# Will this change to a Trainium2 kernel pass its check?

The kernel runs 4 model parts in a row (falcon, t5enc, olmo, t5dec) on the 8 cores of one Trainium2 chip. It is written with Tile and Bass and kept as a source tree under src/, which a build step joins into one file. The check builds it, runs it in the instruction-level simulator with the race detector on, and compares the outputs with a reference. The source before the change passes.

## The change

~~~diff
--- a/src/olmo/layer.py
+++ b/src/olmo/layer.py
@@ -28,13 +28,13 @@
         self.sc, self.pr, self.pn, self.pts, self.x2ps, self.yn = {}, {}, {}, {}, {}, {}
         self.gu, self.fs, self.own_ss, self.gu_fresh, self.ys = {}, {}, {}, set(), []
     def early(self):
-        def hidden():
+        def attention(behind):
+            self.stream(small_loads(self), together=True, name="olmo_small")
+            self.stream(qkv_loads(self), behind=behind, name="olmo_qkv")
+        def hidden(_):
             self.gate_up = gate_up_loads(self)
             self.stream(self.gate_up[:GATE_UP_EARLY], in_flight=IN_FLIGHT, name="olmo_gate_up")
-        def attention():
-            self.stream(small_loads(self), together=True, name="olmo_small")
-            self.stream(qkv_loads(self), name="olmo_qkv")
-        return attention, lambda: make_matrices(self), lambda: self.stream(o_loads(self), name="olmo_o"), hidden
+        return attention, lambda _: make_matrices(self), hidden, lambda _: self.stream(o_loads(self), name="olmo_o")
     @contextmanager
     def exchange(self, also, slots):
         landing_tiles(self)
@@ -138,7 +138,8 @@
         self.nc.scalar.preload_act_table_set("silu_and_others")
         finish_hidden(self, range(14, KD))
         for i in range(NT):
-            self.ex.broadcast("part0", self.y_own[i][:], self.ys[i][:], settle="part", **TO_OWNERS)
+            self.ex.broadcast("yown", self.y_own[i][:], self.ys[i][:], settle="part", **TO_OWNERS)
+        self.ex.arrive("yown", self.y_own, hold=True)
     def down_product(self, load_more):
         self.nc.scalar.preload_act_table_set("natural_log_exp_and_others")
         self.tile("late", [P, 4, CW], F32)
@@ -148,7 +149,7 @@
             if n == 3:
                 down(self, 0, n, (n,))
             send_partials(self, 0, n, "part0")
-        self.ex.arrive("part0", [*self.y_own, self.part_all0])
+        self.ex.arrive("part0", [self.part_all0])
         load_more(self.ex.arrived["part0"])
         for n in range(2):
             down(self, 1, n, (5 + n,))
--- a/src/olmo/plan.py
+++ b/src/olmo/plan.py
@@ -1,4 +1,4 @@
-from src.common.arena import Plan, flat
+from src.common.arena import Plan, flat, view
 from src.common.constants import mark, zero_one
 from src.common.hw import ALU, CW, D, F32, KD, N_CORES, P
 from src.common.stream import Load, by_tile, weight
@@ -9,19 +9,18 @@
     "prob0": 20, "prob1": 21, "qh0": 23, "kh0": 23.5, "qh1": 24, "kh1": 24.5,
     "x2T": 20, **{f"hT{m}": 28 + m / 2 for m in range(FT)}, "yn0": 188, "yn1": 192,
     **{f"part{i}_{n}": 188 + 4 * i + n for i in range(NT) for n in range(4)},
-    "mix_all0": 32, "mix_all1": 36, "part_all0": 76, **{f"part_all1_{n}": 91 + n for n in range(4)},
-    "y_all0": 48, "y_all1": 52.0625, "y_own0": 56.125, "y_own1": 56.65625, "ssq_all": 57.1875,
+    "mix_all0": 32, "mix_all1": 36, "y_all0": 40, "y_all1": 44.125, "y_own0": 48.25, "y_own1": 48.78125, "ssq_all": 49.5,
     "xT": 58, **{f"{name}{i}": 66 + 4 * i + n for n, name in enumerate(TABLES) for i in range(NT)},
     "wd0": 58, "wd1": 66, "wd2": 172, "wd3": 180,
     "grow": 87, "gm8": 88.5, "ang4": 89, "comb": 90, "rep8": 90.53125, "sel4": 90.78125,
-    "wo0": 40, "wo1": 44, "late": 96, "sums": 100,
+    "wo0": 91, "wo1": 80.5, "late": 96, "sums": 100,
     **{f"w{name}{n}": at + 4 * j for n, at in enumerate((116, 124, 132, 140, 96, 104)) for j, name in enumerate("gu")},
     "wg6": 148, "wu6": 156,
 }
 SHELVES = ((0, 20), (74, 76))
 PLAN = Plan(PLACES, SHELVES)
 BEHIND = {"y0": "ssq", "part0": "mix0", "part1": "mix1", "x": "ssq", ("rows", 1): "y1"}
-SLOTS = 7
+SLOTS = 8
 IN_FLIGHT = 4
 GATE_UP_EARLY = 6
 def name_slots(ex):
@@ -34,8 +33,8 @@
     s.mix_all = s.lands(*s.numbered("mix_all", NT, [P, N_CORES, H, P]))
     s.y_all = s.lands(*s.numbered("y_all", NT, [P, N_CORES, YW], F32))
     s.y_own = s.lands(*s.numbered("y_own", NT, [P, YW], F32))
-    s.lands(s.tile("part_all0", [P, N_CORES, CW]))
-    s.part_all1 = s.lands(*s.numbered("part_all1_", 4, [P, 512]))
+    s.part_all0 = view(flat(s.y_all[0]), 0, [N_CORES, CW])
+    s.part_all1 = [view(flat(s.y_all[1]), 1024 * n, [512]) for n in range(4)]
     s.x_next, s.rows1 = flat(s.mix_all[0]), flat(s.mix_all[1], keep=2)
 def attention_tiles(s):
     s.make(dict(stat=[4], rsc=[4]), F32)
--- a/src/t5enc/config.py
+++ b/src/t5enc/config.py
@@ -32,8 +32,8 @@
     A8 M3 A9 N4 P10 Y3 P11 X1 M4 A10 A11 F0.0 N5 O2 O3 M5
 """
 FEED_FORWARD = """
-    F0.1 X2 F0.2 F0.3 X3 O4 O5 X4 F0.4 X5 I0 G1 G2 L1 G3 D0 L0 D1 W0 L2 G4 W1 D2 D3 L3 W2 W3
+    F0.1 X2 F0.2 F0.3 X3 O4 O5 X4 F0.4 X5 I0 G1 L0 G2 L1 G3 D0 D1 W0 G4 W1 D2 D3 L2 W2 W3
 """
-LATE_HIDDEN = "G5"
+LATE_HIDDEN = "G5 L3"
 LATE_ROWS = ((4, 0, 256), (5, 0, 128), (5, 128, 256))
 
--- a/src/t5enc/ffn.py
+++ b/src/t5enc/ffn.py
@@ -2,11 +2,11 @@
 from src.common.handover import rows_to_owners
 from src.common.hw import CW, P, tokens
 from src.common.order import let_sync_see
-from src.common.products import accumulate, evacuate, gelu, onto_every, onto_tokens, times, times_rows
+from src.common.products import accumulate, evacuate, gelu, onto_every, times, times_rows
 from src.common.sections import gated_section
 from src.t5enc.config import HANDED, NF, NT
 from src.t5enc.oproj import ffn_columns
-from src.t5enc.plan import LATE, N_GU, N_OUT, hid_view, mix_view, out_view, slots, ssq_group, xy_view
+from src.t5enc.plan import N_GU, N_OUT, N_SEND, hid_pair, hid_slots, mix_view, out_view, slots, ssq_group, xy_view
 from src.t5enc.qkv import two_halves
 def hidden_products(e, i, j, bank):
     xy, halves = slots(xy_view(e, i)), two_halves(bank)
@@ -17,8 +17,10 @@
     return times_rows(e, two_halves(e.gu[j % N_GU]), two_halves(bank), e.rb2[i % 2][:])
 def gelu_tile(e, j):
     return gelu(e, e.gl[j % N_GU][:], e.gu[j % N_GU][:, 0:P])
+def send_buffer(e, i):
+    return e.hid[i // 2 % N_SEND]
 def multiply(e, i, j):
-    out = e.hid[i % N_GU][:, tokens(j)]
+    out = send_buffer(e, i)[:, tokens(i % 2 * NF + j)]
     return times(e, out, e.gl[j % N_GU][:], e.gu[j % N_GU][:, P : 2 * P])
 def ffn_up(e, i, j):
     bank = e.next_bank()
@@ -33,7 +35,7 @@
         s.at("products", NF): [e.w_g, e.w_u, e.xy[i]],
         s.at("scaled", NF): [*banks, rb2],
         s.at("gated", NF): [],
-        s.at("multiplied", NF): [*e.gu, *e.gl, e.hid[i % N_GU]],
+        s.at("multiplied", NF): [*e.gu, *e.gl, send_buffer(e, i)],
     }
     hooks = {}
     if i + 1 < NT:
@@ -45,20 +47,19 @@
         multiply=lambda j: multiply(e, i, j), buffers=N_GU, lag=1, hooks=hooks,
     )
 def send_hid(e, i):
-    e.spread("hid", i, hid_view(e, i), e.hid[i % N_GU][:])
+    n = i // 2
+    e.spread("hid", n, hid_pair(e, n), send_buffer(e, i)[:])
     e.nc.gpsimd.nop()
-    e.ex.covered(e.arrive("hid", i, [hid_view(e, i)]), ("hid", i))
-    e.hid_ex[i] = e.ex
+    e.ex.covered(e.arrive("hid", n, [hid_pair(e, n)]), ("hid", n))
+    e.hid_ex[n] = e.ex
 def down(e, i, lo, hi, bank=None):
     bank = bank or e.next_bank()
     for m in range(lo // P, hi // P):
         residual = [(e.xyraw[:, m, tokens(i)], e.consts.ident[:])]
         e.products(bank[:, tokens(m)], residual, first=m == lo // P, last=False, skip_group_check=True)
-    hidden = onto_tokens(slots(hid_view(e, i)), e.w_d[:, :, lo:hi], range(8 * NF))
-    accumulate(
-        e, bank[:, lo:hi], hidden, first=False, each=lambda product: e.hid_ex[i].covered(product, ("hid", i)),
-        skip_group_check=True,
-    )
+    hidden = ((hid, e.w_d[:, k, lo:hi]) for k, hid in enumerate(hid_slots(e, i)))
+    covered = lambda product: e.hid_ex[i // 2].covered(product, ("hid", i // 2))
+    accumulate(e, bank[:, lo:hi], hidden, first=False, each=covered, skip_group_check=True)
     evacuate(e, "act", e.outp[i % N_OUT][:, lo:hi], bank[:, lo:hi])
 def send_out(e, i, lo, hi):
     src = e.outp[i % N_OUT][:, lo:hi]
@@ -73,9 +74,8 @@
     e.store(e.out[i * P : (i + 1) * P, :], flat(out_view(e, i)))
     if i == NT - 1:
         return
-    seen = [hid_view(e, i)] if i < HANDED else []
-    seen.append(out_view(e, i))
+    seen = [out_view(e, i)] + [hid_pair(e, 0)] * (i == 1)
     if i == 0:
-        seen += [mix_view(e, n) for n in range(NT)] + [t[:] for t in (*e.xy[:2], *e.xy[4:], *e.ssq)]
+        seen += [mix_view(e, n) for n in range(NT)] + [t[:] for t in (*e.xy, *e.ssq)]
     let_sync_see(e, seen, one_by_one=True)
 
--- a/src/t5enc/layer.py
+++ b/src/t5enc/layer.py
@@ -15,8 +15,8 @@
 from src.t5enc.ffn import down, ffn_unit, ffn_up, send_hid, send_out, store_out
 from src.t5enc.oproj import ffn_columns, ffn_row, ffn_row_on_pool, ffn_stats, project_o, residual_t, send_xy
 from src.t5enc.plan import (
-    HID, LATE, O_BANK, PLAN, PT_BANKS, RINGS, SCRATCH, SLOTS, S_BANKS, ZONE, attention_tiles, bias_loads, down_loads,
-    exchange_tiles, first_tiles, gain_loads, hid_view, mix_view, out_view, qkv_loads, up_loads,
+    LATE, O_BANK, PLAN, PT_BANKS, RINGS, SCRATCH, SLOTS, S_BANKS, ZONE, attention_tiles, bias_loads, down_loads,
+    exchange_tiles, first_tiles, gain_loads, hid_pair, mix_view, out_view, qkv_loads, up_loads,
 )
 from src.t5enc.qkv import first_k, project_qk, project_v, row_broadcast, row_stats, scale_qk, transpose_x
 class Encoder(Layer):
@@ -46,7 +46,8 @@
         exchange_tiles(self)
         self._late_constants()
     def exchange(self):
-        self.lands(self.late_zone[:, 0 : HID], self.zone[:, ZONE // 2 - 16 :], self.scratch[:, SCRATCH // 2 - 16 :])
+        self.lands(*(mix_view(self, i) for i in range(2)))
+        self.lands(self.zone[:, ZONE // 2 - 16 :], self.scratch[:, SCRATCH // 2 - 16 :])
         self.lands(*self.xy, *self.ssq, self.own_rows)
         return self.block(SLOTS)
     def attention(self):
@@ -65,7 +66,7 @@
         run(FEED_FORWARD, steps)
         return Handed([out_view(self, i) for i in range(HANDED)], own=self.own_rows)
     def late_landings(self):
-        return [hid_view(self, NT - 1), *(out_view(self, i) for i in LATE)]
+        return [hid_pair(self, 2), *(out_view(self, i) for i in LATE)]
     def late_hidden(self, ex):
         self.ex = ex
         reload_arithmetic(self, self.colf[:, 0:1])
@@ -76,7 +77,7 @@
             down(self, i, lo, hi, self.bank(bank))
             send_out(self, i, lo, hi)
         if n == len(LATE_ROWS) - 1:
-            let_sync_see(self, [hid_view(self, i) for i in LATE], one_by_one=True)
+            let_sync_see(self, [hid_pair(self, 2)])
     def store_late_rows(self):
         for i in LATE:
             store_out(self, i)
@@ -149,7 +150,6 @@
                 ffn_stats(self, 1)
             if j == NF - 1:
                 later.pop()()
-                send_hid(self, i)
         def unit(i):
             if i == 1:
                 ffn_row(self, i)
@@ -158,7 +158,8 @@
                 ffn_stats(self, i + 1)
             if i == 2:
                 self.arrive("xy", NT - 1, [self.xy[NT - 1]], hold=True)
-            send_hid(self, i)
+            if i % 2:
+                send_hid(self, i)
             if i + 1 < NT:
                 ffn_row_on_pool(self, i + 1)
         def dn(i):
@@ -167,8 +168,8 @@
         def load_down(_):
             self.stream(down_loads(self), behind=self.ex.last_send, name="t5enc_down")
         def load(n):
-            over = {2: [self.xy[2][:], self.xy[3][:]], 3: [hid_view(self, i) for i in range(2, NT) if i not in LATE]}
-            let_sync_see(self, over.get(n, ()), one_by_one=True)
-            self.load_next[n]()
+            if n == 2:
+                let_sync_see(self, [hid_pair(self, 1)])
+            self.load_next[n](self.ex.last_send)
         return {"F": up, "G": unit, "D": dn, "W": lambda i: store_out(self, i), "L": load, "I": load_down}
 
--- a/src/t5enc/plan.py
+++ b/src/t5enc/plan.py
@@ -6,8 +6,8 @@
 N_SN, N_PB, N_PT = 2, 4, 8
 N_XY = 3
 N_GU = 3
+N_SEND = 2
 SSQ_GROUPS = ((0,), (1,), (2, 3), (4, 5))
-N_HID = 4
 N_OUT = 4
 PLACES = {
     **{f"xy{i}": 32 + 4 * i for i in range(NT)},
@@ -18,32 +18,33 @@
     "junk": 87, "mixq0": 87, "mixq1": 87.5, "mixt0": 88, "mixt1": 88.5,
     "xyp0": 89, "xyp1": 89.5, "xyp2": 90, "sq0": 90.5, "sq1": 91, "sq2": 91.5,
     "w_o": 188, "v": 196, "xres": 199.0625, "own_rows": 204.5,
-    **{f"gu{n}": 76 + 0.5 * n for n in range(N_GU)}, **{f"gl{n}": 77.5 + 0.25 * n for n in range(N_GU)},
-    **{f"rb2_{n}": 78.25 + 0.5 * n for n in range(2)}, **{f"hid{n}": 79.25 + 1.25 * n for n in range(N_GU)},
-    "outp0": 83, "outp1": 83.5, "outp2": 85, "outp3": 85.5, **{f"sst{n}": 84 + 0.5 * n for n in range(2)},
+    "hid0": 76, **{f"outp{n}": 78.5 + 0.5 * n for n in range(N_OUT)}, "hid1": 80.5,
+    **{f"gu{n}": 83 + 0.5 * n for n in range(N_GU)}, **{f"gl{n}": 84.5 + 0.25 * n for n in range(N_GU)},
+    **{f"rb2_{n}": 85.25 + 0.5 * n for n in range(2)}, **{f"sst{n}": 95 + 0.5 * n for n in range(2)},
 }
 SHELVES = ((202.0625, 204.5),)
 PLAN = Plan(PLACES, SHELVES)
 RINGS = dict(start=(3, 4, 5, 6, 7, 0, 1, 2), attention=(3,), hand_over=(4, 5, 6, 7, 3), feed_forward=range(8))
 PT_BANKS, O_BANK, S_BANKS = (0, 1), 2, (4, 6)
-ZONE, LATE_ZONE, HID, XYRAW_O = 24 * KB + 32, 23 * KB, 10 * KB, 20 * KB
+ZONE, LATE_ZONE, XYRAW_O = 24 * KB + 32, 23 * KB, 20 * KB
 SN_O = OUT_O = 0
 PB_O = SN_O + N_SN * T * 4
 PT_O = PB_O + N_PB * T * 2
 SCRATCH = PT_O + N_PT * T * 2
 LATE = (NT - 2, NT - 1)
-LATE_SLOTS = len(LATE) + 1 + 1
-SLOTS = 4 * NT + len(SSQ_GROUPS) + HANDED + 1 - len(LATE) - 1
+LATE_SLOTS = 1 + len(LATE) + 1
+SLOTS = 3 * NT + NT // 2 + len(SSQ_GROUPS) + HANDED + 1 - 1 - len(LATE)
 def slots(landed):
     return flat(landed).rearrange("p (k t) -> p k t", t=P)
 def mix_view(e, i):
-    zone, at = (e.late_zone, HID * i) if i < 2 else (e.zone, 4 * KB * (i - 2))
-    return view(zone, at, [8, 2 * P])
+    return view(e.late_zone if i < 2 else e.zone, 4 * KB * (i if i < 2 else i - 2), [8, 2 * P])
 def xy_view(e, i):
     return e.xy[i][:].rearrange("p (r c) -> p r c", r=8)
-def hid_view(e, i):
-    late, n = i % N_HID < 2, i % 2
-    return view(e.late_zone if late else e.zone, HID * n, [8, NF * P])
+def hid_pair(e, n):
+    return view(e.zone if n % 2 else e.late_zone, 0, [8, 2 * NF * P])
+def hid_slots(e, i):
+    pair = hid_pair(e, i // 2).rearrange("p r (i j t) -> p r i j t", i=2, j=NF)
+    return [pair[:, r, i % 2, j, :] for r in range(8) for j in range(NF)]
 def out_view(e, i):
     return view(e.scratch, OUT_O + 4096 * i, [8, CW])
 def ssq_group(i):
@@ -78,7 +79,7 @@
     e.tile("w_d", [P, 8 * NF, CW])
     e.gu, e.gl = e.numbered("gu", N_GU, [P, 2 * P]), e.numbered("gl", N_GU, [P, P])
     e.rb2 = e.numbered("rb2_", 2, [P, P], F32)
-    e.hid, e.outp = e.numbered("hid", N_GU, [P, NF * P]), e.numbered("outp", N_OUT, [P, CW])
+    e.hid, e.outp = e.numbered("hid", N_SEND, [P, 2 * NF * P]), e.numbered("outp", N_OUT, [P, CW])
     e.sst = e.numbered("sst", 2, [P, 8 * 32])
     e.tile("own_rows", [P, HANDED, CW])
 def gain_loads(e):
~~~

## Review

The change moves tiles in the olmo and t5enc plans and reorders loads. Which files make up src, so that the memory planner, exchange and stream code can be located?

~~~text
$ wc -l src/*
     1 src/NAME
   206 src/build.py
    83 src/common/arena.py
    35 src/common/constants.py
   158 src/common/exchange.py
    15 src/common/handover.py
    24 src/common/hw.py
    32 src/common/norms.py
    25 src/common/order.py
   131 src/common/planner.py
    75 src/common/products.py
    75 src/common/program.py
    48 src/common/routes.py
    43 src/common/sections.py
    24 src/common/softmax.py
    54 src/common/stream.py
   115 src/falcon/attention.py
    21 src/falcon/config.py
   113 src/falcon/constants.py
    67 src/falcon/layer.py
    54 src/falcon/ln1.py
    91 src/falcon/mlp.py
    70 src/falcon/oproj.py
    32 src/falcon/output.py
    24 src/falcon/plan.py
   145 src/falcon/qkv.py
     7 src/main.py
    58 src/olmo/attention.py
    25 src/olmo/config.py
    57 src/olmo/ffn.py
    49 src/olmo/final.py
   182 src/olmo/layer.py
    42 src/olmo/oproj.py
    91 src/olmo/plan.py
    69 src/olmo/qkv.py
    57 src/schedule.py
    38 src/t5dec/config.py
    97 src/t5dec/cross_attention.py
    69 src/t5dec/ffn.py
    74 src/t5dec/layer.py
    48 src/t5dec/memory.py
    48 src/t5dec/plan.py
    42 src/t5dec/project.py
   108 src/t5dec/self_attention.py
    46 src/t5enc/attention.py
    38 src/t5enc/config.py
    80 src/t5enc/ffn.py
   173 src/t5enc/layer.py
    53 src/t5enc/oproj.py
   101 src/t5enc/plan.py
    54 src/t5enc/qkv.py
  3467 total
~~~

The listing showed 51 files, with src/olmo/layer.py at 182 lines and src/schedule.py at 57. The change swaps the order of olmo early loads and passes an argument to them. How does src/schedule.py chain the early loads to t5enc?

~~~text
$ cat -n src/schedule.py | sed -n '1,57p'
1	from src.falcon.config import input_shard_spec as spec_falcon
2	from src.falcon.layer import Falcon
3	from src.olmo.config import input_shard_spec as spec_olmo
4	from src.olmo.layer import Olmo
5	from src.t5dec.config import input_shard_spec as spec_t5dec
6	from src.t5dec.layer import Decoder
7	from src.t5enc.config import input_shard_spec as spec_t5enc
8	from src.t5enc.layer import Encoder
9	from src.t5enc.plan import LATE_SLOTS
10	LAYERS = {
11	    "falcon": (Falcon, spec_falcon),
12	    "t5enc": (Encoder, spec_t5enc),
13	    "olmo": (Olmo, spec_olmo),
14	    "t5dec": (Decoder, spec_t5dec),
15	}
16	def shard_spec():
17	    return {f"{name}_{k}": v for name, (_, spec) in LAYERS.items() for k, v in spec().items()}
18	def make_layers(program, ins, outs):
19	    for (name, (layer, _)), out in zip(LAYERS.items(), outs):
20	        yield layer(program, {k.removeprefix(name + "_"): v for k, v in ins.items() if k.startswith(name + "_")}, out)
21	def run(program, ins, outs):
22	    falcon, t5enc, olmo, t5dec = make_layers(program, ins, outs)
23	    stage = program.nc.named_scope
24	    with falcon.exchange_up():
25	        falcon.attention_and_up()
26	    t5enc.load_first()
27	    with falcon.exchange_down():
28	        x = falcon.down()
29	    with stage("t5enc.start"):
30	        t5enc.start(x)
31	    with t5enc.exchange():
32	        with stage("t5enc.attention"):
33	            t5enc.attention()
34	        with stage("t5enc.feed_forward"):
35	            x = t5enc.feed_forward(*olmo.early())
36	    with olmo.exchange(t5enc.late_landings(), LATE_SLOTS):
37	        with stage("t5enc.late_hidden"):
38	            t5enc.late_hidden(olmo.ex)
39	        with stage("olmo.qkv"):
40	            olmo.qkv(x)
41	        with stage("olmo.attention"):
42	            olmo.attention(t5enc.late_rows)
43	        with stage("olmo.output_projection"):
44	            olmo.output_projection(t5enc.late_rows)
45	        with stage("olmo.hidden"):
46	            olmo.hidden(store_late=t5enc.store_late_rows, load_next=t5dec.load_first)
47	        with stage("olmo.down_product"):
48	            olmo.down_product(load_more=t5dec.load_more)
49	        with stage("olmo.final_rows"):
50	            x = olmo.final_rows(begin_next=t5dec.begin)
51	    with t5dec.exchange():
52	        with stage("t5dec.self_attention"):
53	            t5dec.self_attention(x)
54	        with stage("t5dec.cross_attention"):
55	            x2 = t5dec.cross_attention()
56	        with stage("t5dec.feed_forward"):
57	            t5dec.feed_forward(x2)
~~~

The listing also showed that src/common/exchange.py ends at line 158. What do its lines 81 to 158 say about arrivals, semaphores and the close of a block?

~~~text
$ cat -n src/common/exchange.py | sed -n '81,158p'
81	                    group.sources[rank].append(src)
82	        for arm in arms(self.tc):
83	            if plans[arm.rank]:
84	                sent = self._post(arm, name, plans[arm.rank], group)
85	                if apart:
86	                    self.tc.declare_no_dep(sent.ins, group=self._key(None), reason="it shares no bytes with them")
87	    def deliver(self, name, plan, tiles, **how):
88	        self.send(name, plan, **how)
89	        self.arrive(name, tiles)
90	    @property
91	    def last_send(self):
92	        return self.cc.last_trigger
93	    def arrive(self, name, tiles, *, rank=None, hold=False):
94	        due = self._due[name]
95	        if rank is None:
96	            assert len({*due}) == 1 and due[0], (name, due)
97	        count = due[rank or 0]
98	        marker = self.cc.wait_inc(self.slot(name), count, acquire=[t[:] for t in tiles], block_collective=hold)
99	        if rank is None:
100	            del self._due[name]
101	        self.arrived[name] = marker
102	        return marker
103	    def settle(self, name):
104	        group = self._groups[name]
105	        due, sources = group.due, group.sources
106	        group.due, group.sources = [0] * N_CORES, [[] for _ in range(N_CORES)]
107	        if len({*due}) == 1:
108	            every = []
109	            for ap in (ap for one in sources for ap in one):
110	                if not any(ap is one for one in every):
111	                    every.append(ap)
112	            if due[0]:
113	                self.cc.wait_inc(group.slot, due[0], acquire_for_writing=every, block_collective=True)
114	            return
115	        for arm in arms(self.tc):
116	            if due[arm.rank]:
117	                self.cc.wait_inc(
118	                    group.slot, due[arm.rank], acquire_for_writing=sources[arm.rank], block_collective=True
119	                )
120	    def to_rank0(
121	        self, name, tile, pieces, cuts=((0, N_CORES),), *, store=None, own=False, lanes=None, settle=None,
122	        engines=(ENG.Pool,), last=True,
123	    ):
124	        slot_of = {rank: (name, n) for n, (lo, hi) in enumerate(cuts) for rank in range(lo, hi)}
125	        lanes = lanes or [engines_to(rank, 0) for rank in range(N_CORES)]
126	        group = self._group(settle) if settle else None
127	        senders = range(0 if own else 1, N_CORES)
128	        for rank in senders:
129	            self._owe(slot_of[rank], [(0, len(pieces) * len(lanes[rank]))])
130	            for _, src in pieces if group else ():
131	                group.due[rank] += len(lanes[rank])
132	                group.sources[rank].append(src)
133	        for arm in arms(self.tc, engines):
134	            for cols, src in pieces if arm.rank in senders else ():
135	                move = (lanes[arm.rank], src, [(0, tile[:, arm.rank, cols])])
136	                self._post(arm, slot_of[arm.rank], [move], group)
137	            for n, (lo, hi) in enumerate(cuts) if arm.rank == 0 and last else ():
138	                if any(self._due.get((name, n), ())):
139	                    self.arrive((name, n), [tile[:, lo:hi, :]], rank=0)
140	                if store:
141	                    store(lo, hi)
142	        for n in range(len(cuts)) if last else ():
143	            self._due.pop((name, n), None)
144	    def close(self):
145	        for name in self._groups:
146	            self.settle(name)
147	        assert not self._due, f"never awaited: {self._due}"
148	        assert next(self._free, None) is None, "more slots than names"
149	@contextmanager
150	def opened(program, slots, landings):
151	    tc = program.tc
152	    program.blocks += 1
153	    with tc.collective(replica_groups=WHOLE_CHIP, sems=slots, shared_outs=[t[:] for t in landings]) as cc:
154	        ex = Exchange(tc, cc, program.blocks)
155	        yield ex
156	        ex.close()
157	def gather_slots(ex, name, dst, src, settle=None):
158	    ex.gather(name, flat(dst), flat(src), settle=settle, **SPREAD)
~~~

The exchange code shows that close at line 148 requires every slot to be used, and that arrive at line 98 acquires the landing tiles. The new name yown takes a slot. The change moves y_all0 and y_all1 to 40 to 48.2 KB, with part_all0 and part_all1 now views in them; hid is sent in pairs over late_zone and zone. Hazards: landings shared with tiles of t5dec, cross-core reuse of y_all. Where does t5dec place early loads?

~~~text
$ cat -n src/t5dec/plan.py | sed -n '1,48p'
1	from src.common.arena import Plan
2	from src.common.hw import CW, D, F32, KD, N_CORES, P
3	from src.common.stream import Load, as_row, weight
4	from src.t5dec.config import FL, HALF, KF, OWN_TILES, RT, S, T
5	PLACES = {
6	    "wq": 104, "wk": 112, "wv": 120, "wck": 128,
7	    "wg0": 104, "wu0": 109, "wg1": 114, "wu1": 119, **{f"cs_p{n}": 124 + 2 * n for n in range(4)},
8	    "cs_pT0": 132, "cs_pT1": 134,
9	    "wcv": 20, "wo": 87, "wcq": 58, "wco": 66, "wd4": 87, "wd5": 89.5, "cs_pT2": 60, "cs_pT3": 62,
10	    **{f"memT{n}": 172 + 4 * n for n in range(RT)}, "wd6": 172, "wd7": 174.5,
11	    **{f"{name}{n}": 177.5 + 0.5 * (3 * n + i) for n in range(5) for i, name in enumerate(("gs", "gl", "us"))},
12	    **{f"mem{n}": 136 + 4 * n for n in range(OWN_TILES)}, "wg2": 136, "wu2": 141, "wg3": 146, "wu3": 151,
13	    **{f"wd{n}": 156 + 2.5 * n for n in range(4)},
14	    "g_a_row": 84, "g_c_row": 84, "g_m_row": 84.5,
15	    "mix1_all": 0, "u1_all": 4, "mix2_all": 8, "u2_all": 12, "outg": 16, "hid_all": 74,
16	    "kT": 28, "hT": 40, "v": 44,
17	}
18	SHELVES = ((48, 58), (166, 172), (96, 104))
19	PLAN = Plan(PLACES, SHELVES, dict(units=(1, 0)))
20	SLOTS = 3 + 4 + 1 + 5 + 4 + 2 + 2
21	def landing_tiles(st):
22	    slots = [KD, T]
23	    st.make(dict(mix1_all=slots, u1_all=slots, u2_all=slots, mix2_all=[2, KD, HALF], hid_all=[KF, T]))
24	    st.tiles(("rows1", "rows2"), [N_CORES, T], F32)
25	    st.arriving = st.lands(st.mix1_all, st.u1_all, st.u2_all, st.mix2_all, st.hid_all, st.rows1, st.rows2)
26	    st.lands(*st.memT[OWN_TILES:], st.tile("outg", [P, N_CORES, CW]))
27	def attention_tiles(st):
28	    st.memT = st.numbered("memT", RT, [P, KD, P])
29	    st.make(dict(xs=[CW], kT=[2, S], v=[RT, CW]))
30	def row(st, name, n):
31	    return [as_row(st.tile(f"{name}_row", [1, n]), st.ins[name][:])]
32	def square(st, name):
33	    return [weight(st, name, [P, KD, CW], name[0] + "_" + name[1:])]
34	def memory(st, n):
35	    return [Load(st.tile(f"mem{n}", [P, D]), st.ins["mem"][P * n : P * n + P, :])]
36	def gate_up(st, n):
37	    cut = slice(4 * n, 4 * n + 4)
38	    parts = (("wg", "w_gate"), ("wu", "w_up"))
39	    return [weight(st, f"{t}{n}", [P, 4, FL], src, cut=cut) for t, src in parts]
40	def down(st, parts):
41	    return [weight(st, f"wd{n}", [P, 5, CW], "w_down", cut=slice(5 * n, 5 * n + 5)) for n in parts]
42	def first_loads(st):
43	    return row(st, "g_a", D) + memory(st, 0) + square(st, "wck") + square(st, "wq")
44	def key_value_loads(st):
45	    return square(st, "wk") + square(st, "wv")
46	def more_loads(st):
47	    loads = memory(st, 1) + memory(st, 2) + row(st, "g_c", CW) + row(st, "g_m", CW) + square(st, "wcv")
48	    return loads + memory(st, 3) + square(st, "wo") + square(st, "wcq")
~~~

The plan puts the t5dec tiles kT at 28, hT at 40 and v at 44 KB, and opens a shelf at 48 to 58 KB. y_all0 and y_all1 now occupy 40 to 48.2 KB and must outlive the partial sums. Which t5dec tiles are made in load_first, load_more and begin, while olmo still runs?

~~~text
$ cat -n src/t5dec/layer.py | sed -n '1,74p'
1	from src.common.exchange import gather_slots
2	from src.common.handover import own_columns
3	from src.common.hw import KD, P
4	from src.common.program import Layer
5	from src.common.stream import BUSY, FREE
6	from src.t5dec.config import (
7	    DOWN_AHEAD, DOWN_BEHIND, T, UNITS_A, UNITS_B, UNITS_C, WARM_K, WARM_MIX2, WARM_S, WARM_U2, WARM_V, half,
8	)
9	from src.t5dec.cross_attention import cross_attention
10	from src.t5dec.ffn import hidden_tiles, output, slots_part
11	from src.t5dec.memory import memory_units, share_tiles
12	from src.t5dec.plan import (
13	    PLAN, SLOTS, attention_tiles, down, first_loads, gate_up, key_value_loads, landing_tiles, more_loads, square,
14	)
15	from src.t5dec.project import gained, project_residual, residual_by_token, send_square_sums
16	from src.t5dec.self_attention import gains, self_attention
17	class Decoder(Layer):
18	    covers = True
19	    def __init__(self, program, ins, out):
20	        super().__init__(program, ins, out, PLAN)
21	    def load_first(self):
22	        self.stream(first_loads(self), desc=BUSY, name="t5dec_first")
23	    def load_more(self, behind):
24	        self.stream(key_value_loads(self), behind=behind, desc=BUSY, name="t5dec_kv")
25	    def begin(self, part):
26	        if part == 0:
27	            attention_tiles(self)
28	        memory_units(self, UNITS_A[part])
29	        if part == 1:
30	            gains(self, "g_a", [P, KD], "o (p k) -> o k p", 5)
31	    def exchange(self):
32	        landing_tiles(self)
33	        return self.block(SLOTS)
34	    def self_attention(self, x):
35	        [self.x] = x.tiles
36	        self.stream(more_loads(self), behind=x.arrival, desc=BUSY, name="t5dec_more")
37	        own_columns(self, "vector", self.xs[:], self.x)
38	        self_attention(self, WARM_K, WARM_S, WARM_V)
39	        self.stream(gate_up(self, 0) + gate_up(self, 1) + square(self, "wco"), desc=BUSY, name="t5dec_up")
40	        memory_units(self, UNITS_B)
41	        share_tiles(self)
42	        self.ex.settle("mix1")
43	        self._project_self()
44	    def cross_attention(self):
45	        self.ex.settle("shared")
46	        loads = gate_up(self, 2) + gate_up(self, 3) + down(self, DOWN_AHEAD)
47	        self.stream(loads, behind=self.ex.arrived["q1"], desc=FREE, name="t5dec_up2")
48	        cross_attention(self)
49	        self.keep_warm(WARM_MIX2, 3)
50	        x2n, copied = self._project_cross()
51	        self.stream(down(self, DOWN_BEHIND), behind=copied, desc=FREE, name="t5dec_down")
52	        self.keep_warm(WARM_U2, 3)
53	        return x2n
54	    def feed_forward(self, x2n):
55	        hidden_tiles(self)
56	        output(self, x2n)
57	    def _project_self(self):
58	        def send(m, u):
59	            if m == 1:
60	                gather_slots(self.ex, "u1", self.u1_all, u)
61	        x0g = gained(self, "x0g", self.xsT, self.g_c)
62	        parts = [(slice(0, T), lambda k: self.mix1_all[:, k, :])]
63	        self.x1, sq = project_residual(self, "o", "wo", parts, self.xsT, x0g, self.g_c, (2, 3), send)
64	        memory_units(self, UNITS_C[0])
65	        send_square_sums(self, "o", sq, 4, "q1", self.rows1)
66	        gained(self, "x1g", self.x1, self.g_m)
67	        memory_units(self, UNITS_C[1])
68	    def _project_cross(self):
69	        def send(m, u):
70	            gather_slots(self.ex, f"u2{m}", slots_part(self.u2_all, m), u[:, m, :])
71	        parts = [(half(a), lambda k, a=a: self.mix2_all[:, a, k, :]) for a in range(2)]
72	        x2, sq = project_residual(self, "co", "wco", parts, self.x1, self.x1g, self.g_m, (2, 4), send)
73	        send_square_sums(self, "co", sq, 5, "q2", self.rows2)
74	        return residual_by_token(self, x2, (0, 1))
~~~

Those lines show begin(0) making attention_tiles, among them v at 44 KB, and running UNITS_A[0], while load_first places the g_a row, mem0, wck and wq only. The tile v would now lie over y_all1 and the upper end of y_all0. Where do the end of down_product and final_rows call add_partials and begin, in which order?

~~~text
$ cat -n src/olmo/layer.py | sed -n '142,182p'
142	    def down_product(self, load_more):
143	        self.nc.scalar.preload_act_table_set("natural_log_exp_and_others")
144	        self.tile("late", [P, 4, CW], F32)
145	        self.part = [self.tiles([f"part{i}_{n}" for n in range(4)], [P, 512]) for i in range(NT)]
146	        down_late_last(self, 0, (0, 1, 2), (0, 1, 2))
147	        for n in range(4):
148	            if n == 3:
149	                down(self, 0, n, (n,))
150	            send_partials(self, 0, n, "part0")
151	        self.ex.arrive("part0", [*self.y_own, self.part_all0])
152	        load_more(self.ex.arrived["part0"])
153	        for n in range(2):
154	            down(self, 1, n, (5 + n,))
155	            send_partials(self, 1, n, "part1")
156	        down(self, 1, 2, (7, 2))
157	        send_partials(self, 1, 2, "part1")
158	        self.ex.arrive("part1", self.part_all1[:3])
159	        sums = add_partials(self)
160	        for part in range(2):
161	            down(self, 1, 3, (5, 3), part)
162	            send_partials(self, 1, 3, "part13", slice(part * CW, (part + 1) * CW))
163	        square_rows(self, sums, 0)
164	        self.ex.arrive("part13", self.part_all1[3:])
165	    def final_rows(self, begin_next):
166	        begin_next(0)
167	        own_sums(self, 0, 4)
168	        own_rows(self, 0)
169	        rows0 = self.tile("rows0", [P, CW])
170	        norm_and_add(self, 0, 0, rows0[:])
171	        rows_to_all(self.ex, "x", self.x_next, rows0[:])
172	        self.ex.settle("part")
173	        self.store(self.out[0:P, :], self.x_next)
174	        begin_next(1)
175	        own_sums(self, 1, 2)
176	        own_rows(self, 1)
177	        fo = self.bank(3, [P, CW], F32, "fo")
178	        fold_partials(self, fo)
179	        square_rows(self, fo[:], 1)
180	        norm_and_add(self, 1, 4, self.rows1[:, 0, :])
181	        rows_to_rank0(self)
182	        return Handed([self.x_next], arrival=self.ex.arrived["x"])
~~~

What do the functions in src/olmo/final.py read and send?

~~~text
$ cat -n src/olmo/final.py | sed -n '1,49p'
1	from src.common.arena import view
2	from src.common.hw import CW, D, ENG, F32, P
3	from src.common.norms import inv_sqrt_on_act, square_sums
4	from src.common.products import evacuate, plus, scaled_plus, times
5	from src.olmo.config import EPS, TOK, YC, YW
6	def gain_rows(s, bank):
7	    ps = s.bank(bank, [P, CW], F32, "gm")
8	    s.products(ps[:], [(s.rep8[:], s.gm8[:])])
9	    evacuate(s, "act", s.tile("gm", [P, CW])[:], ps[:])
10	def send_partials(s, i, n, name, cols=slice(0, 512)):
11	    part = s.part[i][n][:, cols]
12	    if i:
13	        s.ex.broadcast(name, s.part_all1[n][:, cols], part, settle="part", rearrange="R (S t) f -> S (R t) f")
14	        return
15	    for b in (2 * n, 2 * n + 1):
16	        block = part[:, (b - 2 * n) * CW : (b - 2 * n + 1) * CW]
17	        s.ex.broadcast(name, s.part_all0[b::8, :, :], block, settle="part", rearrange="R (S t) c -> S t R c")
18	def add_partials(s):
19	    half = s.tile("sums", [P, 4, CW], F32)
20	    plus(s, half[:], s.part_all0[:, 0:4, :], s.part_all0[:, 4:8, :])
21	    plus(s, half[:, 0:2, :], half[:, 0:2, :], half[:, 2:4, :])
22	    plus(s, half[:, 0, :], half[:, 0, :], half[:, 1, :])
23	    return half[:, 0, :]
24	def fold_partials(s, ps):
25	    blocks = lambda b: s.part_all1[b // 2][:, b % 2 * CW : (b % 2 + 1) * CW]
26	    s.products(ps[:], ((s.fold[:, 8 - b : 8 - b + P], blocks(b)) for b in range(8)))
27	def own_sums(s, i, bank):
28	    ps = s.own_ss[i] = s.bank(bank, [P, 1], F32, "oss")
29	    s.products(ps[:], ((s.blk[:], s.y_own[i][:, c : c + 1]) for c in range(YC, YW)))
30	def own_rows(s, i):
31	    y, ss = view(s.y_own[i], 0, [CW]), s.tile(f"oss{i}", [P, 1], F32)
32	    inv_sqrt_on_act(s, ss[:], s.own_ss[i][:], 1.0 / D, EPS)
33	    scaled_plus(s, s.late[:, i, :], y, ss[:], s.xown[:, i, :])
34	def square_rows(s, y, i):
35	    st = s.fs[i] = s.tile(f"fs{i}", [P, 2], F32)
36	    square_sums(s, st[:, 0:1], y, s.tile("junk", [P, CW])[:])
37	    times(s, s.late[:, 2 + i, :], y, s.gm[:])
38	def norm_and_add(s, i, bank, out):
39	    st, tot = s.fs[i], s.bank(bank, [P, 1], F32, "ft")
40	    s.products(tot[:], [(s.blk[:], st[:, 0:1])])
41	    inv_sqrt_on_act(s, st[:, 1:2], tot[:], 1.0 / D, EPS)
42	    scaled_plus(s, out, s.late[:, 2 + i, :], st[:, 1:2], s.late[:, i, :])
43	def rows_to_rank0(s):
44	    def store(lo, hi):
45	        at = P + lo * TOK
46	        dst = s.out[at : at + (hi - lo) * TOK, :].rearrange("(r t) (b c) -> (t b) r c", t=TOK, b=8)
47	        s.nc.sync.dma_start(dst, s.rows1[:, lo:hi, :])
48	    pieces, cuts = [(slice(0, CW), s.rows1[:, 0, :])], ((0, 1), (1, 4), (4, 8))
49	    s.ex.to_rank0("rows", s.rows1, pieces, cuts, store=store, engines=(ENG.Pool, ENG.SP))
~~~

The lines show fold_partials reading part_all1, now in y_all1 at 44.125 to 48.2 KB, and own_sums and own_rows reading y_own at 48.25 and 48.78 KB; in program order the reads of y_own0 come after begin(0) and before begin(1), those of y_own1 and of part_all1 in fold_partials after begin(1). Whether those accesses precede writes of v, xs or shelf tiles decides it. What do memory_units and share_tiles write, and into which tiles?

~~~text
$ cat -n src/t5dec/memory.py | sed -n '1,48p'
1	from src.common.hw import BF, KD, P, tokens
2	from src.common.order import run
3	from src.common.products import evacuate, onto_columns, onto_tokens
4	from src.common.routes import ALL_ENGINES
5	from src.t5dec.config import OWN_TILES
6	from src.t5dec.self_attention import gains, own_x_columns
7	def transpose_mem(st, n):
8	    memT, slots = st.memT[n], st.t[f"mem{n}"][:].rearrange("r (d k) -> r k d", k=KD)
9	    for part in range(2):
10	        ps, cut = st.bank(6 + part, [P, 8, P], BF, f"mps{n}{part}"), range(8 * part, 8 * part + 8)
11	        out, blocks = memT[:, cut.start : cut.stop, :], [slots[:, i, :] for i in cut]
12	        st.transpose(ps, out, blocks, (("dve", 0), ("act", 5)))
13	def share_tiles(st):
14	    for n in range(OWN_TILES):
15	        src, dst = st.memT[n][:], st.memT[OWN_TILES + n][:]
16	        st.ex.send(f"mem{n}", lambda rank: [(ALL_ENGINES, src, [(rank ^ 1, dst)])], settle="shared", apart=True)
17	    for n in range(OWN_TILES):
18	        st.ex.arrive(f"mem{n}", [st.memT[OWN_TILES + n]])
19	def k_unit(st, j):
20	    ps = st.bank("units", [P, 2, P], name=f"kps{j}")
21	    for part in range(2):
22	        for ct in range(2):
23	            pairs = onto_columns(st.wck, st.memT[j], ct, range(8 * part, 8 * part + 8))
24	            st.products(ps[:, ct, :], pairs, first=(part, ct) == (0, 0), last=(part, ct) == (1, 1))
25	    evacuate(st, "act", st.kT[:, :, tokens(j)], ps[:])
26	def v_unit(st, j, parts=(0, 1), bank="units", engine="act"):
27	    if 0 in parts:
28	        st.vps = st.bank(bank, [P, st.v.shape[2]], name=f"vps{j}")
29	    ks = range(0 if 0 in parts else KD // 2, KD if 1 in parts else KD // 2)
30	    pairs = onto_tokens(st.memT[j], st.wcv, ks)
31	    st.products(st.vps[:], pairs, first=0 in parts, last=1 in parts)
32	    if 1 in parts:
33	        evacuate(st, engine, st.v[:, j, :], st.vps[:])
34	def small_gains(st):
35	    gains(st, "g_c", [P, 2], "o (q k) -> o k q", 5)
36	    gains(st, "g_m", [P, 2], "o (q k) -> o k q", 4)
37	def memory_units(st, order):
38	    part = lambda n: lambda j: v_unit(st, j, (n,), 0, "dve")
39	    run(order, {
40	        "T": lambda j: transpose_mem(st, j),
41	        "K": lambda j: k_unit(st, j),
42	        "V": lambda j: v_unit(st, j),
43	        "v": part(0),
44	        "w": part(1),
45	        "*": lambda n: st.keep_warm(n, bank=0),
46	        "X": lambda _: own_x_columns(st),
47	        "G": lambda _: small_gains(st),
48	    })
~~~

The units in UNITS_A and the sizes S, RT and OWN_TILES of src/t5dec/config.py were not printed, and gains in src/t5dec was seen only where it is imported and called. Which units run in begin, and which tiles are made with st.tile or make in t5dec?

~~~text
$ grep -rnE 'UNITS_|\bRT\b|\bS, |\bS =|OWN_TILES =|\.tile\(|\.tiles\(|\.numbered\(|\.make\(|def gains|def gained' src/t5dec
src/t5dec/self_attention.py:8:def gains(st, name, shape, pattern, bank):
src/t5dec/self_attention.py:14:    evacuate(st, "dve", st.tile(name, shape, F32)[:], ps[:])
src/t5dec/self_attention.py:16:    ssq = st.tile("ssq1", [P, 1], F32)
src/t5dec/self_attention.py:21:    transpose_gained(st, banks, st.tile("hT", [P, KD, T]), st.x, st.g_a)
src/t5dec/self_attention.py:23:    rs, ms, scale = (st.tile(name, [P, 1], F32) for name in ("rs1", "rs1_ms", "scale1"))
src/t5dec/self_attention.py:27:    column_to_rows(st, ps[:], [rs[:]], st.consts.identf[:], st.tile("rsb1", [P, T], F32)[:])
src/t5dec/self_attention.py:30:    st.transpose(ps, st.tile("xsT", [P, 2, T]), [cols[:, m, :] for m in range(2)])
src/t5dec/self_attention.py:34:    out = st.tile(name, [P, 2, T])
src/t5dec/self_attention.py:44:    evacuate(st, "act", st.tile("vs", [P, CW])[:], ps[:], gain=st.rs1[:])
src/t5dec/self_attention.py:48:    rinv, rb = st.tile("ss_rinv", [P, HL], F32), st.tile("ss_rb", [P, HL, 32], F32)
src/t5dec/self_attention.py:53:    rq = st.tile("ss_rq", [P, T], F32)
src/t5dec/self_attention.py:67:    nm, bias, sums = (st.tile(name, [P, HL], F32) for name in ("ss_nm", "ss_bias", "ss_sum"))
src/t5dec/self_attention.py:68:    prob, scale = st.tile("ss_p", [P, HL, P]), st.scale1[:]
src/t5dec/self_attention.py:83:    pT = st.tile("ss_pT", [P, HL, T])
src/t5dec/self_attention.py:93:    mix = st.tile("ss_mix", [P, 2, T])
src/t5dec/config.py:3:S = 1024
src/t5dec/config.py:9:RT = S // P
src/t5dec/config.py:10:OWN_TILES = RT // 2
src/t5dec/config.py:31:UNITS_A = ("T0", "K0")
src/t5dec/config.py:32:UNITS_B = "T1 K1 X0 T2 K2 V0 G0 V1 T3 V2"
src/t5dec/config.py:33:UNITS_C = ("K3", "K4 K5 V3 K6 V4 V5 K7")
src/t5dec/config.py:34:UNITS_X = ("v6 w6", "v7 w7", "", "")
src/t5dec/layer.py:7:    DOWN_AHEAD, DOWN_BEHIND, T, UNITS_A, UNITS_B, UNITS_C, WARM_K, WARM_MIX2, WARM_S, WARM_U2, WARM_V, half,
src/t5dec/layer.py:28:        memory_units(self, UNITS_A[part])
src/t5dec/layer.py:40:        memory_units(self, UNITS_B)
src/t5dec/layer.py:64:        memory_units(self, UNITS_C[0])
src/t5dec/layer.py:67:        memory_units(self, UNITS_C[1])
src/t5dec/project.py:5:def gained(st, name, res, gain):
src/t5dec/project.py:6:    out = st.tile(name, [P, 2, T], F32)
src/t5dec/project.py:13:    xT = st.tile(f"{name}_x", [P, 2, T], F32)
src/t5dec/project.py:14:    u, sq = st.tile(f"{name}_u", [P, 2, T]), st.tile(f"{name}_sq", [P, 2, T])
src/t5dec/project.py:28:    send_sums(st, to, ps, st.tile(f"{name}_row", [1, T], F32), rows)
src/t5dec/project.py:32:    rs, ms = st.tile(name, [T, 1], F32), st.tile(f"{name}_ms", [T, 1], F32)
src/t5dec/project.py:36:    xn = st.tile("x2n", [P, 2 * P], F32)
src/t5dec/plan.py:4:from src.t5dec.config import FL, HALF, KF, OWN_TILES, RT, S, T
src/t5dec/plan.py:10:    **{f"memT{n}": 172 + 4 * n for n in range(RT)}, "wd6": 172, "wd7": 174.5,
src/t5dec/plan.py:23:    st.make(dict(mix1_all=slots, u1_all=slots, u2_all=slots, mix2_all=[2, KD, HALF], hid_all=[KF, T]))
src/t5dec/plan.py:24:    st.tiles(("rows1", "rows2"), [N_CORES, T], F32)
src/t5dec/plan.py:26:    st.lands(*st.memT[OWN_TILES:], st.tile("outg", [P, N_CORES, CW]))
src/t5dec/plan.py:28:    st.memT = st.numbered("memT", RT, [P, KD, P])
(60 lines in all)
~~~

UNITS_A holds T0 and K0, writing memT0 and kT, so v, hT and xs are not written in begin; g_a in begin(1) follows own_rows(0) in program order. Open is the cross-core reuse of y_all by part0 and part1, which rests on yown proving each core finished reading y_all. What reads y_all in src/olmo/oproj.py, and what produces ys?

~~~text
$ cat -n src/olmo/oproj.py | sed -n '1,42p'
1	from src.common.arena import view
2	from src.common.exchange import COLUMNS
3	from src.common.hw import ALU, AX, BF, CW, D, F32, KD, N_CORES, P, tokens
4	from src.common.norms import inv_sqrt_on_act, square_sums
5	from src.common.products import evacuate, times, turn_blocks
6	from src.olmo.config import EPS, H, YC, YW
7	def o_project(s, i, banks):
8	    ps = [s.bank(b, [P, P], F32, "y") for b in banks]
9	    for k in range(KD):
10	        for c in range(2):
11	            pair = [(s.mix_all[i][:, k // H, k % H, :], s.t[f"wo{k // 8}"][:, k % 8, tokens(c)])]
12	            s.products(ps[c][:], pair, first=k == 0, last=k == KD - 1)
13	    ys = s.tile(f"ysend{i}", [P, YW], F32)
14	    yb = view(ys, 0, [CW])
15	    junk = s.tile("junk", [P, P])
16	    for c in range(2):
17	        square_sums(s, ys[:, YC + c : YC + c + 1], ps[c][:], junk[:])
18	        d = slice((1 - c) * P, (2 - c) * P)
19	        times(s, yb[:, d], ps[1 - c][:], s.ga[:, d])
20	    s.ys.append(ys)
21	    s.ex.gather(f"y{i}", s.y_all[i][:], ys[:], **COLUMNS)
22	def x_part(s, i, banks, first=0):
23	    for q, b in enumerate(banks, first):
24	        ps = s.x2ps[i, q] = s.bank(b, [P, 4, P], F32, "x2")
25	        cuts = [divmod(4 * q + j, 2) for j in range(4)]
26	        blocks = [s.x[i][:, r * CW + h : (r + 1) * CW : 2] for r, h in cuts]
27	        turn_blocks(s, ps, blocks, last=False)
28	def y_norm(s, i):
29	    v, ya = s.nc.vector, s.y_all[i]
30	    st = s.tile(f"n2_{i}", [P, 2], F32)
31	    v.tensor_reduce(out=st[:, 0:1], in_=ya[:, :, YC:YW], axis=AX.XY, op=ALU.add)
32	    inv_sqrt_on_act(s, st[:, 1:2], st[:, 0:1], 1.0 / D, EPS)
33	    yn = s.yn[i] = s.tile(f"yn{i}", [P, N_CORES, CW])
34	    for q in range(4):
35	        rr = slice(2 * q, 2 * q + 2)
36	        evacuate(s, "dve", yn[:, rr, :], ya[:, rr, 0:YC].bitcast(BF), gain=st[:, 1:2])
37	def y_parts(s, i):
38	    for q, engine in enumerate(("act", "act", "dve", "dve")):
39	        ps = s.x2ps[i, q]
40	        cuts = [divmod(4 * q + j, 2) for j in range(4)]
41	        turn_blocks(s, ps, [s.yn[i][:, r, h:CW:2] for r, h in cuts], first=False)
42	        evacuate(s, engine, s.x2T[:, 4 * q : 4 * q + 4, tokens(i)], ps[:])
~~~

The lines show ysend written in o_project (lines 13 to 21), before y_norm reads y_all on the vector engine (lines 29 to 36), so the yown sends do not depend through their source on those reads. Whether the sending engine itself waits for the hidden products likely matters for the race. Which engine does finish_hidden in src/olmo/ffn.py use?

~~~text
$ cat -n src/olmo/ffn.py | sed -n '1,57p'
1	from src.common.hw import ACTF, F32, KD, P, tokens
2	from src.common.products import evacuate, times
3	from src.common.sections import GATED, Steps, gated_section
4	from src.olmo.config import FT, T
5	def gate_up_open(s, ms):
6	    for m in ms:
7	        s.gu[m] = s.bank(m, [P, 2, T], F32, f"gu{m}")
8	        s.gu_fresh.add(m)
9	def gate_up_pair(s, m, j, k, cols=slice(0, T)):
10	    return s.wgu[j, k // 2][:, k % 2, tokens(m)], s.x2T[:, k, cols]
11	def gate_up(s, ms, ks, cols=slice(0, T)):
12	    for k in ks:
13	        for m in ms:
14	            for j in range(2):
15	                pair = [gate_up_pair(s, m, j, k, cols)]
16	                s.products(s.gu[m][:, j, cols], pair, first=m in s.gu_fresh, last=k == KD - 1, skip_group_check=True)
17	                s.gu_fresh.discard(m)
18	def finish_hidden(s, ks):
19	    nc, steps = s.nc, Steps(s.tc, "gate_up", [step for step in GATED if step != "scaled"])
20	    s.hT, sg = s.numbered("hT", FT, [P, T]), s.numbered("sg", 2, [P, T], F32)
21	    weights = list({id(s.wgu_tile[j, k // 2]): s.wgu_tile[j, k // 2] for k in ks for j in range(2)}.values())
22	    done = {steps.at("products", FT): [*weights, s.x2T], steps.at("gated", FT): []}
23	    done |= {steps.at("multiplied", m + 1): [s.hT[m], s.gu[m]] for m in range(FT)}
24	    done[steps.at("multiplied", FT)] += sg
25	    def products(m):
26	        for k in ks:
27	            for j in range(2):
28	                pair = [gate_up_pair(s, m, j, k)]
29	                last = s.products(s.gu[m][:, j, :], pair, first=False, last=k == KD - 1, skip_group_check=True)
30	        return last
31	    gated_section(
32	        s, steps, FT, done, products=products,
33	        gate=lambda m: nc.scalar.activation(sg[m % 2][:], s.gu[m][:, 0, :], ACTF.Silu),
34	        multiply=lambda m: times(s, s.hT[m][:], s.gu[m][:, 1, :], sg[m % 2][:]),
35	        buffers=2,
36	        last=lambda: steps.wait(nc.gpsimd, "products", 1),
37	    )
38	def down(s, i, n, banks, part=None):
39	    w = 512 // len(banks)
40	    for c in range(len(banks)) if part is None else (part,):
41	        ps = s.bank(banks[c], [P, w], F32, "dn")
42	        down_sum(s, ps, i, n * 512 + c * w, range(FT))
43	        down_copy(s, ps, i, n, c)
44	def down_sum(s, ps, i, lo, ks):
45	    w = lambda k: s.wd[k // 2][:, k % 2, lo : lo + ps.shape[1]]
46	    pairs = ((s.hT[k][:, tokens(i)], w(k)) for k in ks)
47	    s.products(ps[:], pairs, first=ks[0] == 0, last=ks[-1] == FT - 1)
48	def down_copy(s, ps, i, n, c=0):
49	    w = ps.shape[1]
50	    evacuate(s, "dve" if (n + c) % 2 and i == 0 else "act", s.part[i][n][:, c * w : (c + 1) * w], ps[:])
51	def down_late_last(s, i, ns, banks):
52	    ps = {n: s.bank(b, [P, 512], F32, "dn") for n, b in zip(ns, banks)}
53	    for ks in (range(0, 4), range(4, 6), range(6, FT)):
54	        for n in ns:
55	            down_sum(s, ps[n], i, n * 512, ks)
56	            if ks[-1] == FT - 1:
57	                down_copy(s, ps[n], i, n)
~~~

Line 36 makes gpsimd wait for the first product step, placed in finish_hidden before the yown sends in program order; products follow x2T, whose inputs are the y_all reads, so the cross-core reuse is likely ordered. The order of the yown sends behind the y_all reads likely rests on the last hook of gated_section. Where does src/common/sections.py call last, and on which engine queue does the wait stand?

~~~text
$ cat -n src/common/sections.py | sed -n '1,43p'
1	class Steps:
2	    def __init__(self, tc, name, names):
3	        self.sems = {n: tc.alloc_semaphore(f"{name}_{n}") for n in names}
4	    def at(self, name, count):
5	        return self.sems[name], count
6	    def wait(self, engine, name, count):
7	        engine.wait_ge(self.sems[name], count)
8	    def ran(self, name, inst):
9	        inst.then_inc(self.sems[name], 1)
10	GATED = ("products", "scaled", "gated", "multiplied")
11	SUMMED = ("products", "copied")
12	def summed_section(layer, steps, done, *, products, copy, name=None):
13	    with layer.tc.tile_critical(name=name, done=done):
14	        steps.ran("products", products())
15	        steps.wait(layer.nc.scalar, "products", 1)
16	        steps.ran("copied", copy())
17	def gated_section(
18	    layer, steps, n, done, *, products, gate, multiply, buffers, scale=None, lag=0, hooks=None, last=None
19	):
20	    act, dve = layer.nc.scalar, layer.nc.vector
21	    with layer.tc.tile_critical(done=done):
22	        for j in range(n):
23	            steps.ran("products", products(j))
24	        for j in range(n + lag):
25	            if j < n:
26	                if scale:
27	                    if j >= buffers:
28	                        steps.wait(dve, "multiplied", j - buffers + 1)
29	                    steps.wait(dve, "products", j + 1)
30	                    steps.ran("scaled", scale(j))
31	                    steps.wait(act, "scaled", j + 1)
32	                else:
33	                    steps.wait(act, "products", j + 1)
34	                    if j >= buffers:
35	                        steps.wait(act, "multiplied", j - buffers + 1)
36	                steps.ran("gated", gate(j))
37	            if hooks and j in hooks:
38	                hooks[j]()
39	            if j >= lag:
40	                steps.wait(dve, "gated", j - lag + 1)
41	                steps.ran("multiplied", multiply(j - lag))
42	        if last:
43	            last()
~~~

The last hook stands inside the critical section and makes gpsimd wait on products, so the yown sends likely follow x2T and hence all y_all reads. wait_inc itself was not opened, nor the DMA wait limits, so both stay likely rather than closed. Does the changed kernel pass the check?

## Verdict

1. The change puts the partial sums into y_all0 and y_all1, moves wo0 and wo1, sends hid in pairs, and moves L0 and the wo loads.
2. part over y_all: before, part_all0 and part_all1 had their own bytes. ysend precedes y_norm (oproj.py 13 to 36), so the source of yown proves nothing. finish_hidden, however, makes gpsimd wait for products (ffn.py 36), which need x2T and so the reads of y_all. The held arrival of yown then likely keeps part sends behind every core. This risk weighs most and comes out ordered.
3. t5dec v at 44 KB: begin runs T0 and K0, which do not write v; fold_partials precedes self_attention, where v is first written. g_a at 48.5 KB follows own_rows(0).
4. hid_pair(0) over mix 0 and 1 follows xy1; hid_pair(1) over mix 2 to 5 follows the held xy5 arrival; hid_pair(2) is a landing of the olmo exchange.
5. Still open: wait_inc's code and the DMA wait limits were not read; they are weighed as unlikely to fail.

Forecast: passes.

## The check

~~~text
tile_stack_falcon_t5_olmo_t5dec_b.py: 49 modules, 3313 lines
Relative error of output 0 in the simulator: 4.741e-03
Relative error of output 1 in the simulator: 6.352e-03
Relative error of output 2 in the simulator: 7.200e-03
Relative error of output 3 in the simulator: 8.179e-03
1 passed
~~~

## What the pass rests on

The run passed with relative errors from 4.741e-03 to 8.179e-03. The strongest candidate for the guard is the held arrival of yown, a kind of wait that the docstring of wait_inc (lib/concourse/tile.py, from line 727) describes. What does a wait without block_collective still order, and what does one with it execute on Pool?

~~~text
$ cat -n lib/concourse/tile.py | sed -n '727,806p'
(library or docs, not printed)
~~~

The wait_inc text showed that on one of a block's own slots a wait with block_collective becomes a Pool wait that holds back this collective's later sends until the count is reached; without it the marker itself executes nothing, though this core's later accesses of the acquire buffers still wait for the arrivals. Does the kernel lose its safety when the yown arrival in src/olmo/layer.py is no longer held, with the same count, buffers and sends otherwise?

The held yown arrival makes Pool wait until every core has sent its ysend rows, which finish_hidden likely places behind that core's y_norm reads of y_all. The part0 and part1 sends follow on Pool and overwrite y_all0 and y_all1 on the other cores. Without the hold, a fast core may send its partial sums as soon as its own down product is ready, while a slower core still reads y_all in y_norm. The kernel should likely fail with a data race between those remote writes and the vector engine's reads.

~~~diff
--- a/src/olmo/layer.py
+++ b/src/olmo/layer.py
@@ -139,7 +139,7 @@
         finish_hidden(self, range(14, KD))
         for i in range(NT):
             self.ex.broadcast("yown", self.y_own[i][:], self.ys[i][:], settle="part", **TO_OWNERS)
-        self.ex.arrive("yown", self.y_own, hold=True)
+        self.ex.arrive("yown", self.y_own)
     def down_product(self, load_more):
         self.nc.scalar.preload_act_table_set("natural_log_exp_and_others")
         self.tile("late", [P, 4, CW], F32)
~~~

The build likely succeeds and the simulated run stops with a RaceCondition, a remote write of part0 into y_all0 on another core against a y_norm read of y_all there.

~~~text
tile_stack_falcon_t5_olmo_t5dec_b.py: 49 modules, 3313 lines
E   concourse.bass_interp.WorkerRaceCondition: Worker process crashed during simulation: 3 (exit code 1), 4 (exit code 1), 5 (exit code 1), 7 (exit code 1), 8 (exit code 1)
E   Worker 3 raised bass_rust.RaceCondition: Multi-core race on y_all0_16983: prior op issued by core 2, current op issued by core 4 (detected on core 2)
E   WRITE(y_all0_16983) without proper synchronization with prior op READ(y_all0_16983) which is core 2 DVE instruction #518, but this WRITE is only synchronized with core 2 DVE instructions through #517.
E   Prior Instruction I-18713 : DVE TensorReduce wait:S[SP_sequencer_88]>=11 out=[dt.float32@n2_0_18712_set:[[2, 128], [1, 1]]] in=[dt.float32@y_all0_16983_set+128:[[1040, 128], [130, 8], [1, 2]]] op=AluOpType.add axis=AxisListType.XY  update:S[DVE_88]++1 layer=timed_kernel/olmo.hidden
E   Current Instruction I-19248 :  PL RemoteDMABroadcastHostgenTriggerAnt wait:S[Activation_88]>=303 out=[dt.bfloat16@y_all0_16983_set:[[16640, 16], [1, 2048]]] in=[dt.bfloat16@part0_0_19210_set:[[512, 128], [1, 256]]] contiguous_bytes=512 remote_sem=122 remote_sem_name=collective_1_88 local_sem_update=SyncUpdate(sync_type='semaphore', id=129, ant_name='collective_8_88', update_mode='sem-add-imm', update_value=16, update_reg=None) src_stride_d=4194304 src_stride_i=262144 src_stride_j=0 dst_stride_s=512 dst_stride_i=2097152 dst_stride_j=0 dim_i=16 dim_j=1 dst_shared=False cce=0 cce_dtype=0 replica_group_size=8 port_peer_only=False  layer=timed_kernel/olmo.down_product
E   Prior READ AP: PhysicalAccessPattern(ap=[[1040, 128], [130, 8], [1, 2]], offset=128, dtype=dt.float32, dynamic_ap_info=None, memref='y_all0_16983', memsetref='y_all0_16983_set', shape_register=None, bass_ap=None)
E   Current WRITE AP: PhysicalAccessPattern(ap=[[16640, 16], [1, 256]], offset=1024, dtype=dt.bfloat16, dynamic_ap_info=None, memref='y_all0_16983', memsetref='y_all0_16983_set', shape_register=None, bass_ap=None)
E   Shadow view of prior READ:2981
E   Shadow view of current WRITE:3296
E   Prior Instruction Traceback:
E     File "test_sim_stack_falcon_t5_olmo_t5dec_b.py", line 1161, in test_tile_stack_falcon_t5_olmo_t5dec_b
E       _rtest()
E     File "test_sim_stack_falcon_t5_olmo_t5dec_b.py", line 867, in test_tile_stack_falcon_t5_olmo_t5dec_b
E       _ret = tile_stack_falcon_t5_olmo_t5dec_b_kernel(tc, ins, outs)
E     File "src/main.py:7, in tile_stack_falcon_t5_olmo_t5dec_b_kernel
E       schedule__run(program, ins, outs)
E     File "src/schedule.py:46, in schedule__run
E       olmo.hidden(store_late=t5enc.store_late_rows, load_next=t5dec.load_first)
E     File "src/olmo/layer.py:123, in hidden
E       olmo_oproj__y_norm(self, 0)
E     File "src/olmo/oproj.py:31, in olmo_oproj__y_norm
E       v.tensor_reduce(out=st[:, 0:1], in_=ya[:, :, olmo_config__YC:olmo_config__YW], axis=common_hw__AX.XY, op=common_hw__ALU.add)
E   Current Instruction Traceback:
E     File "test_sim_stack_falcon_t5_olmo_t5dec_b.py", line 1161, in test_tile_stack_falcon_t5_olmo_t5dec_b
E       _rtest()
E     File "test_sim_stack_falcon_t5_olmo_t5dec_b.py", line 867, in test_tile_stack_falcon_t5_olmo_t5dec_b
E       _ret = tile_stack_falcon_t5_olmo_t5dec_b_kernel(tc, ins, outs)
E     File "src/main.py:7, in tile_stack_falcon_t5_olmo_t5dec_b_kernel
E       schedule__run(program, ins, outs)
E     File "src/schedule.py:48, in schedule__run
E       olmo.down_product(load_more=t5dec.load_more)
E     File "src/olmo/layer.py:151, in down_product
E       olmo_final__send_partials(self, 0, n, "part0")
E     File "src/olmo/final.py:17, in olmo_final__send_partials
E       s.ex.broadcast(name, s.part_all0[b::8, :, :], block, settle="part", rearrange="R (S t) c -> S t R c")
E     File "src/common/exchange.py:40, in broadcast
E       count = self.cc.remote_dma_broadcast_einops(
E     File "concourse/tile.py", line 989, in remote_dma_broadcast_einops
E     File "concourse/bass.py", line 830, in remote_dma_broadcast_einops
E   (The other workers' errors are in this exception's `raised`, and on stderr.)
1 failed
~~~

## Why

In the changed kernel part_all0 is a view of y_all0, so a part0 send overwrites bytes that y_norm reads on the receiving core. In src/common/exchange.py hold=True becomes block_collective=True; by the wait_inc docstring in lib/concourse/tile.py, a wait so marked on one of the block's own slots executes on Pool and keeps this collective's later sends back until the count is reached. With yown held the check passed; with only hold=True removed, a part0 send from core 4 raced with y_norm's DVE TensorReduce of y_all0 on core 2. That yown itself follows the y_all reads probably rests on the gpsimd wait in src/olmo/ffn.py, which the runs do not isolate.

Partial sums sent into y_all0 raced when the yown arrival was not held and passed when it was; before the change, with part_all0 apart from y_all0, the kernel passed too.

Read before the verdict: src/schedule.py:1-57, src/common/exchange.py:81-158, src/t5dec/plan.py:1-48, src/t5dec/layer.py:1-74, src/olmo/layer.py:142-182, src/olmo/final.py:1-49, src/t5dec/memory.py:1-48, src/olmo/oproj.py:1-42, src/olmo/ffn.py:1-57, src/common/sections.py:1-43.
